# Will this change to a Trainium2 kernel pass its check?

The kernel runs 3 model parts in a row (fnetb, mingru, cerebras) on the 8 cores of one Trainium2 chip. It is written with Tile and Bass and kept as a source tree under src/, which a build step joins into one file. The check builds it, runs it in the instruction-level simulator with the race detector on, and compares the outputs with a reference. The source before the change passes.

## The change

~~~diff
--- a/src/cerebras/intake.py
+++ b/src/cerebras/intake.py
@@ -31,14 +31,14 @@
         c.holds(tick, mem["h_t"], c.bank[h], mem["cols"])
     c.holds(c.pe, *c.names("rows_in", "ident"), c.bank[0], c.bank[1])
     return {j: ready[j] for i in range(3) for j in (i, 6 + i, 3 + i, 9 + i)}
-def flip_others(core, counts):
+def flip_others(core, counts, ready):
     c, mem, out, bank = core, core.mem, core.mem["h_half"], core.bank[0][:, 0:384].rearrange("p (i t) -> p i t", i=6)
     wait(c.PE, c.dve, counts[0])
     wait(c.PE, c.act, counts[1])
     for i in range(6):
         ins = c.PE.matmul(bank[:, i, :], lhsT=mem["rows_in"][64:128, 128 * i : 128 * i + 128], rhs=mem["ident"][64:128, 64:128], start=True, stop=True)
     v = c.pe.by(ins)
-    wait(c.DVE, *c.act.now)
+    waits(c.DVE, ready.values())
     c.DVE.tensor_copy(out[:, :, 0:64], mem["h_t"][:, bass.ds(c.places.first[6], 6), :])
     wait(c.DVE, c.pe, v)
     columns = lambda name: mem["cols"][:, bass.ds(c.places.first[6] + c.columns.first[name], 6)].unsqueeze(2).broadcast_to([128, 6, 64])
--- a/src/cerebras/out.py
+++ b/src/cerebras/out.py
@@ -7,7 +7,7 @@
     wait(c.PE, c.pool, c.sliced)
     c.PE.matmul(out, lhsT=mem["ident"][:], rhs=mem["x_slice"][:], start=True, stop=False)
     c.PE.matmul(out, lhsT=mem["ones"][:], rhs=mem["o_bias"][:], start=False, stop=False)
-    warm(c, 12)
+    warm(c, 40)
     wait(c.PE, *c.links.mix.now)
     for head in range(12):
         g, i = divmod(head, 3)
--- a/src/cerebras/plan.py
+++ b/src/cerebras/plan.py
@@ -14,7 +14,7 @@
     "x_own": ("act", 37760, (128, 192), F32), "end_bias": ("act", 30368, (1, 192), BF),
     "x_slice": ("act", 30752, (128, 192), BF), "peak": ("act", 31136, (64, 16), F32), "y_own": ("act", 31200, (128, 192), BF),
     "wide_rows": ("act", 31584, (128, 1536), BF), "h2_t": ("act", 0, (128, 12, 128), BF), "hidden3": ("act", 3072, (128, 6, 128), BF),
-    "shares": ("act", 6144, (128, 1536), BF), "came": ("act", 9216, (128, 8, 192), BF),
+    "shares": ("act", 6144, (128, 1536), BF), "came": ("act", 26112, (128, 8, 192), BF),
 }
 def by_fours(source):
     return source.rearrange("b h s e -> (b h s e)").rearrange("(q p x) -> p q x", p=128, x=512)
--- a/src/common/shared.py
+++ b/src/common/shared.py
@@ -4,7 +4,7 @@
     "send": ("act", 12288, (128, 768), BF), "rows": ("act", 13824, (128, 768), BF), "keep": ("act", 15360, (128, 768), BF),
     **{f"recv{e}": ("act", 16896 + 1536 * e, (128, 768), BF) for e in range(4)},
     "stat": ("act", 39424, (128, 8), F32), "raw": ("act", 39456, (128, 12), F32), "spare": ("act", 39520, (128, 8), F32),
-    "recv4": ("act", 33120, (128, 768), BF), "own": ("act", 38528, (128, 2, 128), BF),
+    "recv4": ("act", 34656, (128, 768), BF), "own": ("act", 38528, (128, 2, 128), BF),
     "square_sums": ("act", 39552, (128, 2), F32), "diag": ("act", 13824, (128, 128), BF),
 }
 
--- a/src/plan.py
+++ b/src/plan.py
@@ -29,7 +29,7 @@
     deep, shallow = (lambda: core.stream.keep(DEEP)), (lambda: core.stream.keep(DEPTH))
     rows += [*gates[1:3], shallow, *gates[3:], *keys(2, 4), *y, *o, *keys(4, 7), deep, *gated[:2], *early(0, 2), *keys(7, 10), *gated[2:], shallow]
     rows += [*keys(10, 14), *gated_down, deep, *early(2, 8), shallow, *keys(14, 16), *later(8, 12), ("block sent",), *heads[:2], ("rows sent",)]
-    rows += [*heads[2:], *later(12, 16), *dense[:7]]
-    rows += [("mixed",), lambda: core.stream.cut_at(SHORT), *dense[7:9], ("summed",), lambda: core.stream.cut_at(RUN), *dense[9:]]
+    rows += [*heads[2:], *later(12, 16), *dense[:6]]
+    rows += [("mixed",), lambda: core.stream.cut_at(SHORT), *dense[6:8], ("summed",), lambda: core.stream.cut_at(RUN), *dense[8:]]
     core.stream.list(rows)
 
--- a/src/schedule.py
+++ b/src/schedule.py
@@ -131,7 +131,7 @@
     sums.send(c, 3, blocks.product(c, 0, counts), s=0)
     c.marks["block sent"] = c.sum_sent
     c.stream.pump()
-    c.keys.flip("adadadada")
+    c.keys.flip("adadadadadadad")
     return counts
 def hand_over(c, counts):
     summed = sums.receive(c, 3)
@@ -143,14 +143,13 @@
     wait(c.POOL, c.dve, d)
     row_in, stat_in = c.mem["row_in"], c.mem["stat_in"][:, 0:4]
     own, other = (lambda t: lambda r: t[64 * (r % 2) : 64 * (r % 2) + 64]), (lambda t: lambda r: t[64 - 64 * (r % 2) : 128 - 64 * (r % 2)])
-    c.links.fan_out(c.links.rows, (row_in[0:64], own(rows[:])))
-    c.marks["rows sent"] = c.pool, c.links.fan_out(c.links.others, (row_in[64:128], other(rows[:])))
+    c.marks["rows sent"] = c.pool, c.links.fan_out(c.links.rows, (row_in[0:64], own(rows[:])))
     c.stream.pump()
     counted = norm.stats(c, [rows[:, 0:384], rows[:, 384:768]], cerebras.EPS, True, [(c.act, a), (c.dve, d)], quick=True)
     wait(c.POOL, *counted[1])
     stat = c.mem["stat"][:, 0:4]
     c.links.fan_out(c.links.stats, (stat_in[0:64], own(stat)))
-    v = c.links.fan_out(c.links.others, (stat_in[64:128], other(stat)), await_=(c.links.rows, c.links.stats))
+    v = c.links.fan_out(c.links.others, (row_in[64:128], other(rows[:])), (stat_in[64:128], other(stat)), await_=(c.links.rows, c.links.stats))
     c.holds(c.pool, *c.names("rows", "row_in", "stat", "stat_in"))
     c.holds(c.dve, rows)
     return v
@@ -163,16 +162,16 @@
 def attention(c, arrived):
     mem = c.mem
     c.stream.pump()
-    c.keys.flip("adadadada")
+    c.keys.flip("adad")
     assert c.keys.n == BANKS
     c.stream.pump()
     normalized = intake.normalize(c, [(c.pool, arrived)], slice(0, 64))
-    warm(c, 24)
+    warm(c, 8)
     ready = intake.flip(c, normalized)
     normalized = intake.normalize(c, [c.links.others.now], slice(64, 128))
     warm(c, 6)
     q = heads.query(c, ready)
-    half = intake.flip_others(c, normalized)
+    half = intake.flip_others(c, normalized, ready)
     preload(c, F.Exp)
     scores.cached(c, c.keys, q, 0, 48)
     k = heads.key(c, half)
@@ -191,18 +190,19 @@
     preload(c, F.Sqrt)
     mix.exchange(c, mixed)
     c.stream.pump()
+def dense_part(c):
+    output.exchange(c, output.project(c))
+    c.stream.pump()
+    c.holds(c.pool, *c.parts[0])
     a, d = sums.send(c, 4, blocks.product(c, 1, c.gated))
     c.second_read = [(c.act, a), (c.dve, d)]
-def dense_part(c):
-    output.exchange(c, output.project(c))
+    c.stream.pump()
+    warm(c, 40)
+    ready = widen.flip(c, widen.normalize(c))
+    preload(c, F.Gelu_apprx_tanh)
     blocks.second(c)
-    c.stream.pump()
-    c.holds(c.pool, *c.parts[0])
     wait(c.POOL, *c.dve.now)
     send_rows(c, 1, lambda r: c.mem["keep" if r % 2 else "rows"][:])
-    warm(c, 90)
-    ready = widen.flip(c, widen.normalize(c))
-    preload(c, F.Gelu_apprx_tanh)
     warm(c, 12)
     dense.exchange(c, dense.shares(c, ready))
     c.holds(c.pool, *c.parts[1])
~~~

## Review

The diff moves came to act offset 26112 and recv4 to act offset 34656, so two tiles may now share bytes with live neighbours. This look opens src/cerebras/plan.py, which the diff edits. Which tiles lie at or around 26112 and 34656 in the act region, and what sizes do they have?

~~~text
$ cat -n src/cerebras/plan.py | sed -n '1,60p'
1	from src.common.arena import BF, F32
2	TENSORS = {
3	    "v_bias": ("const", 5440, (1, 384), BF), "o_bias": ("const", 6208, (1, 192), BF), "ones32": ("const", 6592, (128, 1), F32),
4	    "quarter": ("const", 6624, (128, 192), BF),
5	    "flipped_keys": ("keys", 0, (128, 192, 128), BF), "values": ("values", 0, (128, 48, 512), BF),
6	    "row_in": ("act", 16896, (128, 768), BF), "rows_in": ("act", 23040, (128, 768), BF), "stat_in": ("act", 39584, (128, 8), F32),
7	    "h_half": ("act", 10240, (128, 6, 128), BF), "gained": ("act", 1536, (128, 384), F32), "k_out": ("act", 11776, (128, 192), BF),
8	    "k_in": ("act", 18432, (128, 192), BF), "v_out": ("act", 23040, (128, 384), BF), "v_in": ("act", 21696, (64, 384), BF),
9	    "all_mix": ("act", 26112, (128, 8, 192), BF),
10	    "all_x": ("act", 18432, (128, 8, 102), F32), "x_sent": ("act", 29600, (128, 102), F32), "h_t": ("act", 3072, (128, 12, 64), BF), "q_t": ("act", 4608, (128, 192), BF),
11	    "k_t": ("act", 4992, (128, 192), BF), "qk": ("act", 5376, (128, 192), F32), "new_v": ("act", 36608, (64, 384), BF),
12	    "spread": ("act", 37376, (64, 3, 64), BF), "scores": ("act", 0, (128, 192), F32), "weights": ("act", 768, (64, 384), BF),
13	    "fourfold": ("act", 23040, (64, 3, 4, 128), BF), "weights_t": ("act", 34656, (128, 4, 192), BF), "mix_t": ("act", 36192, (128, 192), BF),
14	    "x_own": ("act", 37760, (128, 192), F32), "end_bias": ("act", 30368, (1, 192), BF),
15	    "x_slice": ("act", 30752, (128, 192), BF), "peak": ("act", 31136, (64, 16), F32), "y_own": ("act", 31200, (128, 192), BF),
16	    "wide_rows": ("act", 31584, (128, 1536), BF), "h2_t": ("act", 0, (128, 12, 128), BF), "hidden3": ("act", 3072, (128, 6, 128), BF),
17	    "shares": ("act", 6144, (128, 1536), BF), "came": ("act", 9216, (128, 8, 192), BF),
18	}
19	def by_fours(source):
20	    return source.rearrange("b h s e -> (b h s e)").rearrange("(q p x) -> p q x", p=128, x=512)
21	def keys(ins, first, last):
22	    source = by_fours(ins["cerebras_k_past"])
23	    return [(f"key{i}", source[:, 3 * i : 3 * i + 3, :], (128, 3, 512), 2) for i in range(first, last)]
24	def values(ins, tensor, first, last, key):
25	    source = by_fours(ins["cerebras_v_past"])
26	    return [(f"value{i}", source[:, 3 * i : 3 * i + 3, :], tensor, tensor[:, 3 * i : 3 * i + 3, :], key) for i in range(first, last)]
27	def heads(ins):
28	    chunks = lambda name, c: ins[f"cerebras_w_{name}"].rearrange("(k c p) d -> k p c d", p=128, c=c)
29	    return [(f"c{n}{k}", chunks(n, 2 * u)[k], (128, 2 * u, 384), u) for n, u in (("q", 2), ("k", 1), ("v", 1)) for k in range(3)]
30	def dense(ins):
31	    up = ins["cerebras_w_up"].rearrange("(k c p) d -> k p c d", p=128, c=2)
32	    down = ins["cerebras_w_down"]
33	    rows = [("co", ins["cerebras_w_o"].rearrange("(c p) d -> p c d", p=128), (128, 12, 192), 3)]
34	    return rows + [(f"cu{k}", up[k], (128, 2, 768), 2) for k in range(6)] + [(f"cd{k}", down[128 * k : 128 * k + 128, :], (128, 1536), 2) for k in range(6)]
~~~

The table gives all_mix the 3072 bytes from 26112, where the diff puts came, and weights_t the 1536 bytes from 34656, where it puts recv4; old recv4 at 33120 lay within wide_rows (31584 to 34656). This look opens src/schedule.py from the diff. In which order do the hand-over and attention use their tiles?

~~~text
$ cat -n src/schedule.py | sed -n '92,171p'
92	    c.keys.flip("aaaaaa")
93	    counted = finish.mean_square(c, kept, mingru.EPS)
94	    c.keys.flip("a")
95	    warm(c, 26)
96	    flipped = flip(c, mem["xt1"], [(c.dve, norm.diagonal(c, counted))], mem["keep"], mem["diag"], mingru.GAIN)
97	    c.keys.flip("dddd")
98	    ready = sums.share(c, 1, mem["xt1"], flipped)
99	    send_rows(c, 0, lambda r: mem["keep"][:])
100	    c.holds(c.dve, mem["keep"])
101	    c.holds(c.act, mem["keep"])
102	    preload(c, F.Sigmoid)
103	    gates.forget_and_feed(c, mem["xt1"], 0, ready[0])
104	    begun = sides.begin(c, mem["xt1"])
105	    gates.forget_and_feed(c, mem["xt1"], 1, ready[1])
106	    joined = carry.join(c, scan.ends(c))
107	    sided = sides.end(c, mem["xt1"], begun)
108	    carry.exchange(c, joined)
109	    c.stream.pump()
110	    c.late = Late(c.ACT, c.rank_on_act)
111	    prepared = trail.prepare(c, sided)
112	    c.keys.flip("aaaaaaaa")
113	    received = carry.receive(c)
114	    c.keys.flip("aaaaa")
115	    counts = trail.trail(c, carry.combine(c, received), prepared)
116	    c.stream.pump()
117	    product = lambda s: out.product(c, s, "go", 6, lambda f: (c.dve, counts[s, f]), "out_bias")
118	    sums.send(c, 2, product(1))
119	    preload(c, F.Sqrt)
120	    product(0)
121	def gated_part(c):
122	    mem = c.mem
123	    c.keys.flip("adada")
124	    summed = sums.receive(c, 2)
125	    c.stream.pump()
126	    wait(c.ACT, *c.rows_sent)
127	    ready = turn_over(c, 2, summed, mingru.EPS, False, mem["xt0"], mingru.MLP_GAIN, keep=mem["keep"], idle=16, function=F.Silu)
128	    counts = gated.up(c, mem["xt0"], ready)
129	    preload(c, F.Sqrt)
130	    c.stream.pump()
131	    sums.send(c, 3, blocks.product(c, 0, counts), s=0)
132	    c.marks["block sent"] = c.sum_sent
133	    c.stream.pump()
134	    c.keys.flip("adadadada")
135	    return counts
136	def hand_over(c, counts):
137	    summed = sums.receive(c, 3)
138	    rows = c.mem["rows"]
139	    a, d = sums.copy(c, 0, rows, [n for _, n in summed])
140	    c.gated = counts
141	    wait(c.POOL, *c.links.cast.now)
142	    wait(c.POOL, c.act, a)
143	    wait(c.POOL, c.dve, d)
144	    row_in, stat_in = c.mem["row_in"], c.mem["stat_in"][:, 0:4]
145	    own, other = (lambda t: lambda r: t[64 * (r % 2) : 64 * (r % 2) + 64]), (lambda t: lambda r: t[64 - 64 * (r % 2) : 128 - 64 * (r % 2)])
146	    c.links.fan_out(c.links.rows, (row_in[0:64], own(rows[:])))
147	    c.marks["rows sent"] = c.pool, c.links.fan_out(c.links.others, (row_in[64:128], other(rows[:])))
148	    c.stream.pump()
149	    counted = norm.stats(c, [rows[:, 0:384], rows[:, 384:768]], cerebras.EPS, True, [(c.act, a), (c.dve, d)], quick=True)
150	    wait(c.POOL, *counted[1])
151	    stat = c.mem["stat"][:, 0:4]
152	    c.links.fan_out(c.links.stats, (stat_in[0:64], own(stat)))
153	    v = c.links.fan_out(c.links.others, (stat_in[64:128], other(stat)), await_=(c.links.rows, c.links.stats))
154	    c.holds(c.pool, *c.names("rows", "row_in", "stat", "stat_in"))
155	    c.holds(c.dve, rows)
156	    return v
157	def residual(c):
158	    x_slice, row_in = c.mem["x_slice"], c.mem["row_in"]
159	    wait(c.POOL, *c.links.others.now)
160	    columns = lambda r, i: row_in[64 * i : 64 * i + 64, 192 * (r % 4) : 192 * (r % 4) + 192]
161	    c.sliced = c.links.put_in_order(c.links.slices, lambda h: x_slice[64 * h : 64 * h + 64, :], columns)
162	    c.holds(c.pool, row_in, x_slice)
163	def attention(c, arrived):
164	    mem = c.mem
165	    c.stream.pump()
166	    c.keys.flip("adadadada")
167	    assert c.keys.n == BANKS
168	    c.stream.pump()
169	    normalized = intake.normalize(c, [(c.pool, arrived)], slice(0, 64))
170	    warm(c, 24)
171	    ready = intake.flip(c, normalized)
~~~

The diff also reorders dense_part at the end of src/schedule.py and moves a send there from attention. This look reads the tail of that file. What stands between output.exchange, sums.send with index 4, blocks.second and dense.exchange before the change?

~~~text
$ cat -n src/schedule.py | sed -n '172,240p'
172	    normalized = intake.normalize(c, [c.links.others.now], slice(64, 128))
173	    warm(c, 6)
174	    q = heads.query(c, ready)
175	    half = intake.flip_others(c, normalized)
176	    preload(c, F.Exp)
177	    scores.cached(c, c.keys, q, 0, 48)
178	    k = heads.key(c, half)
179	    pair.send_key(c, k)
180	    residual(c)
181	    scores.cached(c, c.keys, q, 48, 160)
182	    multiplied = scores.multiply(c, q, pair.receive_key(c))
183	    scored = scores.cached(c, c.keys, q, 160, 192)
184	    new = scores.new(c, multiplied)
185	    c.stream.pump()
186	    scored = scores.copy(c, scored)
187	    shared = lambda: pair.send_value(c, heads.value(c))
188	    d, a, spread = weights.rows(c, scored, new, shared)
189	    ready = weights.columns(c, d, a)
190	    mixed = mix.whole(c, ready, spread, lambda: pair.receive_value(c))
191	    preload(c, F.Sqrt)
192	    mix.exchange(c, mixed)
193	    c.stream.pump()
194	    a, d = sums.send(c, 4, blocks.product(c, 1, c.gated))
195	    c.second_read = [(c.act, a), (c.dve, d)]
196	def dense_part(c):
197	    output.exchange(c, output.project(c))
198	    blocks.second(c)
199	    c.stream.pump()
200	    c.holds(c.pool, *c.parts[0])
201	    wait(c.POOL, *c.dve.now)
202	    send_rows(c, 1, lambda r: c.mem["keep" if r % 2 else "rows"][:])
203	    warm(c, 90)
204	    ready = widen.flip(c, widen.normalize(c))
205	    preload(c, F.Gelu_apprx_tanh)
206	    warm(c, 12)
207	    dense.exchange(c, dense.shares(c, ready))
208	    c.holds(c.pool, *c.parts[1])
209	    warm(c, 30)
210	    last.finish(c, dense.total(c), c.third)
~~~

The lines showed the sums.send with index 4 standing last in attention, then output.exchange, blocks.second, send_rows and widen; the change puts that sum after output.exchange, and blocks.second after widen.flip. This look follows blocks and the sums calls by name. Where are sums.send, sums.receive, second_read, recv4 and third set or read?

~~~text
$ grep -rnE 'def (product|second|send|receive|copy|share|put_in_order|fan_out|send_rows|warm|waits|wait|exchange|put|cast)\b|second_read|recv|c\.third|c\.parts|"came"|all_mix|weights_t|"rows"|"keep"|"wide_rows"|"send"' src
src/schedule.py:20:    c.parts = [[c.nc.dram_tensor(f"gather{i}{n}", [256, 768], BF) for n in range(4)] for i in (0, 1)]
src/schedule.py:21:    c.third = c.nc.dram_tensor("gather2", [128, 1536], BF)
src/schedule.py:28:    stores = [(wide(outs[i][256 * n : 256 * n + 256, :]), wide(part[:, :])) for i, parts in enumerate(c.parts) for n, part in enumerate(parts)]
src/schedule.py:29:    for some in (stores, [(outs[2][:, :], c.third[:, :])]):
src/schedule.py:36:def send_rows(c, i, mine):
src/schedule.py:37:    v = c.links.to_root(i, lambda r: c.parts[i][r // 2][128 * (r % 2) : 128 * (r % 2) + 128, :], mine)
src/schedule.py:39:    c.holds(c.pool, *c.names("keep", "rows"), *c.parts[i])
src/schedule.py:80:        flipped = flip(c, xt, [(c.dve, d), (c.act, a)], c.mem["rows"], c.mem["ident"], gain, bias)
src/schedule.py:96:    flipped = flip(c, mem["xt1"], [(c.dve, norm.diagonal(c, counted))], mem["keep"], mem["diag"], mingru.GAIN)
src/schedule.py:99:    send_rows(c, 0, lambda r: mem["keep"][:])
src/schedule.py:100:    c.holds(c.dve, mem["keep"])
src/schedule.py:101:    c.holds(c.act, mem["keep"])
src/schedule.py:127:    ready = turn_over(c, 2, summed, mingru.EPS, False, mem["xt0"], mingru.MLP_GAIN, keep=mem["keep"], idle=16, function=F.Silu)
src/schedule.py:138:    rows = c.mem["rows"]
src/schedule.py:154:    c.holds(c.pool, *c.names("rows", "row_in", "stat", "stat_in"))
src/schedule.py:195:    c.second_read = [(c.act, a), (c.dve, d)]
src/schedule.py:200:    c.holds(c.pool, *c.parts[0])
src/schedule.py:202:    send_rows(c, 1, lambda r: c.mem["keep" if r % 2 else "rows"][:])
src/schedule.py:208:    c.holds(c.pool, *c.parts[1])
src/schedule.py:210:    last.finish(c, dense.total(c), c.third)
src/common/sums.py:2:def product(core, s, terms):
src/common/sums.py:12:def copy(core, s, out, counts):
src/common/sums.py:21:def send(core, e, counts, s=1):
src/common/sums.py:22:    c, out, into = core, core.mem["send"], core.mem[f"recv{e}"]
src/common/sums.py:31:def receive(core, e):
src/common/sums.py:32:    c, counts, came = core, [], core.mem[f"recv{e}"]
src/common/sums.py:39:def share(core, e, xt, ready):
src/common/norm.py:68:    c, st, rows, n = core, core.mem["stat" + of], core.mem["rows" + of], pieces[0].shape[1]
src/common/shared.py:4:    "send": ("act", 12288, (128, 768), BF), "rows": ("act", 13824, (128, 768), BF), "keep": ("act", 15360, (128, 768), BF),
src/common/shared.py:5:    **{f"recv{e}": ("act", 16896 + 1536 * e, (128, 768), BF) for e in range(4)},
src/common/shared.py:7:    "recv4": ("act", 33120, (128, 768), BF), "own": ("act", 38528, (128, 2, 128), BF),
src/common/tick.py:15:def wait(eng, tick, value):
src/common/tick.py:19:def waits(eng, pairs):
src/common/consts.py:25:def put(core, tick, name, vector):
src/common/exchange.py:69:    def fan_out(self, arrived, *pieces, await_=()):
src/common/exchange.py:71:        def send(arm, rank):
src/common/exchange.py:79:    def put_in_order(self, arrived, theirs, mine):
src/common/ready.py:2:def warm(core, n):
src/fnetb/down.py:2:def product(core, s, xt, ready):
src/fnetb/columns.py:2:def product(core, s, ready):
(78 lines in all)
~~~

The grep pointed to src/common/sums.py:21-38 for sums.send, sums.receive and the recv tiles, and to src/common/exchange.py for fan_out. This look reads the first of them. What does sums.send wait for before the bytes of the peer's recv4 are written, and what does sums.receive wait for?

~~~text
$ cat -n src/common/sums.py | sed -n '1,60p'
1	from src.common.tick import wait
2	def product(core, s, terms):
3	    c, counts = core, []
4	    for h in (0, 1):
5	        for i, (lhsT, rhs, ready) in enumerate(terms):
6	            if ready:
7	                wait(c.PE, *ready)
8	            ins = c.PE.matmul(c.bank[2 * s + h][:, 0:384], lhsT=lhsT, rhs=rhs(h), start=i == 0, stop=i == len(terms) - 1)
9	        counts.append(c.pe.by(ins))
10	    c.holds(c.pe, c.bank[2 * s], c.bank[2 * s + 1])
11	    return counts
12	def copy(core, s, out, counts):
13	    c = core
14	    wait(c.ACT, c.pe, counts[0])
15	    a = c.act.by(c.ACT.copy(out[:, 0:384], c.bank[2 * s][:, 0:384]))
16	    wait(c.DVE, c.pe, counts[1])
17	    d = c.dve.by(c.DVE.tensor_copy(out[:, 384:768], c.bank[2 * s + 1][:, 0:384]))
18	    c.holds(c.act, out, c.bank[2 * s])
19	    c.holds(c.dve, out, c.bank[2 * s + 1])
20	    return a, d
21	def send(core, e, counts, s=1):
22	    c, out, into = core, core.mem["send"], core.mem[f"recv{e}"]
23	    for eng in (c.ACT, c.DVE):
24	        wait(eng, *c.links.sent.now)
25	    a, d = copy(c, s, out, counts)
26	    wait(c.POOL, c.act, a)
27	    wait(c.POOL, c.dve, d)
28	    c.sum_sent = c.pool, c.links.to_pair(c.links.pair[e], c.links.sent, into[:], out[:])
29	    c.holds(c.pool, into, out)
30	    return a, d
31	def receive(core, e):
32	    c, counts, came = core, [], core.mem[f"recv{e}"]
33	    wait(c.PE, *c.links.pair[e].now)
34	    for h in (0, 1):
35	        ins = c.PE.matmul(c.bank[h][:, 0:384], lhsT=c.mem["ident"][:], rhs=came[:, 384 * h : 384 * h + 384], start=False, stop=True, skip_group_check=True)
36	        counts.append((c.pe, c.pe.by(ins)))
37	    c.holds(c.pe, came, c.mem["ident"], c.bank[0], c.bank[1])
38	    return counts
39	def share(core, e, xt, ready):
40	    c = core
41	    for tick, n in ready:
42	        wait(c.POOL, tick, n)
43	    c.links.to_pair(c.links.shared[e], c.links.lent, xt[:, 1], xt[:, 0])
44	    c.holds(c.pool, xt)
45	    return [ready, [c.links.shared[e].now]]
~~~

The grep also placed fan_out, which the changed hunk of hand_over calls with two pieces at once, and put_in_order at src/common/exchange.py:69-79. This look reads that file. How does each link count arrivals, and what does await_ do?

~~~text
$ cat -n src/common/exchange.py | sed -n '20,99p'
20	        self.sent, self.lent, self.cast, self.read = (tick(n) for n in ("sent", "lent", "cast", "read"))
21	        self.pair, self.shared = ([tick(f"{n}{e}") for e in range(k)] for n, k in (("pair", 5), ("shared", 3)))
22	        self.ends, self.mix, self.x = (tick(n) for n in ("ends_in", "mix_in", "x_in"))
23	        self.shares = tick("shares_in")
24	        self.rows, self.stats, self.slices = (tick(n) for n in ("rows_in", "stats_in", "slices_in"))
25	        self.others, self.keys, self.news = (tick(n) for n in ("others_in", "keys_in", "news_in"))
26	        self.hello = tick("hello")
27	        self.root = [tick(f"root{i}") for i in range(3)]
28	        self.reads = dict.fromkeys(range(8), 0)
29	        self.waited = dict.fromkeys(range(8), 0)
30	    def to_pair(self, arrived, read, theirs, mine):
31	        c = self.core
32	        for arm in c.POOL.switch_core_id(n=ARMS):
33	            c.POOL.remote_dma(theirs, mine, arrived.sem, read.sem, **route(arm, arm.logical % 8 ^ 1))
34	        arrived.arrives(16)
35	        read.arrives(16)
36	        return c.pool.by(c.POOL.nop())
37	    def gather(self, arrived, theirs, mine, settle=True, pattern="R p f -> S p R f"):
38	        c, G = self.core, self.core.POOL
39	        G.remote_dma_broadcast_einops(theirs, mine, arrived.sem, self.cast.sem, repeat=pattern)
40	        self.cast.arrives(G.remote_dma_broadcast_local_sem_inc)
41	        arrived.arrives(16)
42	        if settle:
43	            wait(G, *self.cast.now)
44	        c.pool.by(G.nop())
45	    def deal(self, arrived, theirs, mine):
46	        c, G = self.core, self.core.POOL
47	        G.remote_dma_broadcast_einops(theirs, mine, arrived.sem, self.cast.sem, rearrange="R p (S f) -> S p R f")
48	        self.cast.arrives(G.remote_dma_broadcast_local_sem_inc)
49	        arrived.arrives(16)
50	        wait(G, *self.cast.now)
51	        c.pool.by(G.nop())
52	    def arms(self, send, landed=None, settle=True):
53	        c, after = self.core, dict(self.reads)
54	        for arm in c.POOL.switch_core_id(n=ARMS):
55	            rank = arm.logical % 8
56	            after[rank] = self.reads[rank] + send(arm, rank)
57	            if landed:
58	                if settle and after[rank] > self.waited[rank]:
59	                    c.POOL.wait_ge(self.read.sem, after[rank])
60	                landed(rank)
61	        self.reads = after
62	        if landed and settle:
63	            self.waited = dict(after)
64	        return c.pool.by(c.POOL.nop())
65	    def transfer(self, arm, rank, arrived, theirs, mine, by=route):
66	        to = by(arm, rank)
67	        self.core.POOL.remote_dma(theirs, mine, arrived.sem, self.read.sem, **to)
68	        return engines(to)
69	    def fan_out(self, arrived, *pieces, await_=()):
70	        G, transfer = self.core.POOL, self.transfer
71	        def send(arm, rank):
72	            to = range(rank, 8, 2) if rank < 2 else ()
73	            return sum(transfer(arm, r, arrived, theirs, mine(r), share_out) for theirs, mine in pieces for r in to)
74	        def landed(rank):
75	            for tick in await_:
76	                G.wait_ge(tick.sem, 8)
77	        arrived.arrives(8 * len(pieces))
78	        return self.arms(send, landed if await_ else None, settle=False)
79	    def put_in_order(self, arrived, theirs, mine):
80	        send = lambda arm, rank: sum(self.transfer(arm, rank, arrived, theirs(rank % 2 ^ i), mine(rank, i)) for i in (0, 1))
81	        return self.arms(send, lambda rank: self.core.POOL.wait_ge(arrived.sem, 32))
82	    def to_root(self, i, theirs, mine):
83	        G, arrived = self.core.POOL, self.root[i]
84	        send = lambda arm, rank: self.transfer(arm, 0, arrived, theirs(rank), mine(rank))
85	        return self.arms(send, lambda rank: G.wait_ge(arrived.sem, 96) if rank == 0 else None)
86	    def greet(self, after):
87	        c, t = self.core, self.core.mem["hello"]
88	        v = c.dve.by(c.DVE.memset(t[:, 0:8], 0.0))
89	        wait(c.POOL, c.dve, v)
90	        wait(c.POOL, *after)
91	        send = lambda arm, rank: self.transfer(arm, rank ^ 1, self.hello, t[:, 8:16], t[:, 0:8])
92	        self.arms(send, lambda rank: c.POOL.wait_ge(self.hello.sem, 16))
93	        c.holds(c.dve, t)
94	        c.holds(c.pool, t)
~~~

The lines showed a peer writing recv4 through POOL after copy of bank 2 and 3, sums.receive adding recv{e} into banks 0 and 1 after pair[e], and others counting 8 per piece, 16 in total both ways. This look greps src/mingru/blocks.py. Which banks, tiles and waits does it name?

~~~text
$ grep -rnE 'bank\[|wait\(|waits\(|keep|gated_down|def |import|hold|take|done|second_read|matmul' src/mingru/blocks.py
1:from concourse import bass, mybir
2:from src.common import sums
3:from src.common.tick import wait, waits
5:def mark_own(core):
8:    wait(c.DVE, c.dve, v)
10:    c.holds(c.dve, own, ident)
11:def product(core, b, counts):
17:    terms.append((mem["own"][:, b, :], lambda h: mem["keep"][:, 384 * h : 384 * h + 384], c.owned))
18:    done = sums.product(c, b, terms)
19:    c.holds(c.pe, *c.names("hidden", "own", "keep"))
22:    return done
23:def second(core):
25:    wait(c.DVE, *c.links.pair[4].now)
26:    waits(c.DVE, c.second_read)
27:    c.dve.by(c.DVE.tensor_tensor(mem["keep"][:], mem["send"][:], mem["recv4"][:], op=ADD))
28:    c.holds(c.dve, *c.names("keep", "send", "recv4"))
~~~

The previous lines showed blocks.second, whose place the diff changes, in src/mingru/blocks.py. This look lists the import lines under src, among them those of src/schedule.py for blocks, out, widen and dense, and definitions such as keep and pump. Which modules are they?

~~~text
$ grep -rnE '^from|^import|def second|def keep|def pump|def cut_at|def holds|def flip_others|def flip\(|BANKS =|DEEP|SHORT|RUN\b|def take|def list' src
src/main.py:1:from src.schedule import run
src/schedule.py:1:from concourse import mybir
src/schedule.py:2:from src import plan
src/schedule.py:3:from src.cerebras import config as cerebras, dense, finish as last, heads, intake, mix, out as output, pair, prepare, scores, weights, widen
src/schedule.py:4:from src.cerebras.keys import BANKS, Keys
src/schedule.py:5:from src.common import consts, norm, sums
src/schedule.py:6:from src.common.arena import BF
src/schedule.py:7:from src.common.core import Core
src/schedule.py:8:from src.common.flip import flip
src/schedule.py:9:from src.common.held import Late, Places, slots
src/schedule.py:10:from src.common.ready import preload, spare, warm
src/schedule.py:11:from src.common.tick import wait
src/schedule.py:12:from src.fnetb import angles, columns, config as fnetb, down, finish, tables, tokens, up
src/schedule.py:13:from src.mingru import blocks, carry, config as mingru, gates, out, scan, sides, trail, up as gated
src/common/sums.py:1:from src.common.tick import wait
src/common/flip.py:1:from concourse import mybir
src/common/flip.py:2:from src.common.tick import wait, waits
src/common/flip.py:11:def flip(core, xt, ready, rows, by, gain, bias=None):
src/common/norm.py:1:from concourse import mybir
src/common/norm.py:2:from src.common.consts import EPS
src/common/norm.py:3:from src.common.rsqrt import rsqrt
src/common/norm.py:4:from src.common.tick import wait
src/common/arena.py:1:from concourse import mybir
src/common/core.py:1:from src.common.arena import Arena
src/common/core.py:2:from src.common.columns import Columns
src/common/core.py:3:from src.common.exchange import Links
src/common/core.py:4:from src.common.stream import Stream
src/common/core.py:5:from src.common.tick import Tick
src/common/core.py:29:    def holds(self, tick, *tensors):
src/common/stream.py:1:from src.common.arena import REGION
src/common/stream.py:2:from src.common.tick import Tick, wait, waits
src/common/stream.py:3:UNIT, UNITS, DEPTH, DEEP = 1536, REGION["ring"][1] // 1536, 6, 9
src/common/stream.py:4:RUN, SHORT = 1536, 512
src/common/stream.py:23:        self.core, self.ticks = core, [Tick(core.tc, f"load{i}") for i in range(DEEP)]
src/common/stream.py:25:        self.flown, self.run, self.depth = [], RUN, DEPTH
src/common/stream.py:27:    def list(self, rows):
src/common/stream.py:40:    def cut_at(self, run):
src/common/stream.py:42:    def keep(self, depth):
src/common/stream.py:44:    def pump(self):
src/common/stream.py:65:            tick = self.ticks[len(self.flown) % DEEP]
(165 lines in all)
~~~

The grep showed blocks.second waiting on DVE for pair[4] and second_read, so that the counts of copy come before it reads send and overwrites keep; other imports point to src/common/stream.py. The diff lists fewer dense rows before mixed while product 1 leaves gated_down unread for longer. How does the ring wait for slots and marks?

~~~text
$ cat -n src/common/stream.py | sed -n '1,80p'
1	from src.common.arena import REGION
2	from src.common.tick import Tick, wait, waits
3	UNIT, UNITS, DEPTH, DEEP = 1536, REGION["ring"][1] // 1536, 6, 9
4	RUN, SHORT = 1536, 512
5	PART = 2048
6	def cut(out, source, most):
7	    shape = out.shape
8	    n, d = (1, shape[1]) if len(shape) == 2 else shape[1:]
9	    run = most if 2 * d > most else None
10	    if len(shape) == 2:
11	        k = -(-2 * d // PART)
12	        return [(out[:, i * d // k : (i + 1) * d // k], source[:, i * d // k : (i + 1) * d // k], run) for i in range(k)]
13	    if run:
14	        return [(out[:, i, :], source[:, i, :], run) for i in range(n)]
15	    step = -(-n // -(-2 * n * d // PART))
16	    return [(out[:, i : min(i + step, n), :], source[:, i : min(i + step, n), :], None) for i in range(0, n, step)]
17	class Load:
18	    def __init__(self, name, source, shape, units, at):
19	        self.name, self.source, self.shape, self.units, self.at = name, source, shape, units, at
20	        self.tensor, self.landed, self.freed = None, [], None
21	class Stream:
22	    def __init__(self, core):
23	        self.core, self.ticks = core, [Tick(core.tc, f"load{i}") for i in range(DEEP)]
24	        self.rows, self.loads, self.by_name, self.next, self.head, self.issued = [], [], {}, 0, 0, 0
25	        self.flown, self.run, self.depth = [], RUN, DEPTH
26	        self.placed = {}
27	    def list(self, rows):
28	        for row in rows:
29	            if callable(row) or len(row) != 4:
30	                self.rows.append(row)
31	                continue
32	            name, source, shape, units = row
33	            if self.head % UNITS + units > UNITS:
34	                self.head += UNITS - self.head % UNITS
35	            load = Load(name, source, shape, units, self.head)
36	            self.head += units
37	            self.rows.append(load)
38	            self.loads.append(load)
39	            self.by_name[name] = load
40	    def cut_at(self, run):
41	        self.run = run
42	    def keep(self, depth):
43	        self.depth = depth
44	    def pump(self):
45	        while self.next < len(self.rows) and self.write(self.rows[self.next]):
46	            self.next += 1
47	    def write(self, row):
48	        c = self.core
49	        if isinstance(row, Load):
50	            return self.ring_load(row)
51	        if callable(row):
52	            row()
53	            return True
54	        if len(row) == 1:
55	            if row[0] in c.marks:
56	                wait(c.SP, *c.marks[row[0]])
57	            return row[0] in c.marks
58	        if row[4] not in c.free:
59	            return False
60	        self.placed[row[0]] = self.fly(row[3], row[1], row[2], c.free[row[4]])
61	        return True
62	    def fly(self, out, source, tensor, free):
63	        c, raised = self.core, []
64	        for to, piece, run in cut(out, source, self.run):
65	            tick = self.ticks[len(self.flown) % DEEP]
66	            if len(self.flown) >= self.depth:
67	                wait(c.SP, *self.flown[-self.depth])
68	            waits(c.SP, free)
69	            self.flown.append((tick, tick.by(c.SP.dma_start(out=to, in_=piece, max_dma_last_dim=run), 16)))
70	            raised.append(self.flown[-1])
71	            c.holds(tick, tensor)
72	        return raised
73	    def ring_load(self, load):
74	        c, i = self.core, self.issued
75	        over = [x for x in self.loads[:i] if x.at < load.at + load.units - UNITS and x.at + x.units > load.at - UNITS]
76	        if any(x.freed is None for x in over):
77	            return False
78	        load.tensor = c.mem.place(load.name, "ring", load.at % UNITS * UNIT, load.shape)
79	        load.landed = self.fly(load.tensor[:], load.source, load.tensor, [(c.pe, max(x.freed for x in over))] if over else [])
80	        self.issued += 1
~~~

The stream lines showed that a ring load is refused while an overlapped load is unfreed; the old source also pumped before product 1, so co was placed before gated_down was freed, likely harmless. product 1 writes banks 2 and 3 after output.project. Which banks does output use, and which waits stand beside them?

~~~text
$ grep -rnE 'bank|marks\[|wait\(c\.PE|waits\(c\.PE|c\.holds\(c\.(dve|act|pe), ' src/cerebras/out.py
5:    c, mem, out = core, core.mem, core.bank[0][:, 0:192]
7:    wait(c.PE, c.pool, c.sliced)
11:    wait(c.PE, *c.links.mix.now)
18:    c.holds(c.pe, *c.names("ident", "x_slice", "ones", "o_bias", "all_mix"), c.bank[0])
22:    out = c.bank[0][:, 0:192]
26:    c.marks["summed"] = c.dve, v
30:    c.holds(c.dve, x, mem["x_own"], c.bank[0])
~~~

The diff replaces the DVE wait on all of ACT in flip_others by waits on ready. This look reads src/cerebras/intake.py from the diff. Which engines write h_t and cols, does ready carry every one of them, and is waits imported there?

~~~text
$ cat -n src/cerebras/intake.py | sed -n '1,60p'
1	from concourse import bass, mybir
2	from src.common.flip import gained
3	from src.common.tick import wait, waits
4	from src.cerebras.config import BIAS, GAIN
5	A, IDENTITY = mybir.AluOpType, mybir.ActivationFunctionType.Identity
6	def normalize(core, arrived, at):
7	    c, (x, rows, st) = core, (t[at] for t in core.names("row_in", "rows_in", "stat_in"))
8	    for eng in (c.DVE, c.ACT):
9	        waits(eng, arrived)
10	    a = c.act.by(c.ACT.activation(rows[:, 512:768], x[:, 512:768], IDENTITY, bias=st[:, 3:4], scale=st[:, 2:3]))
11	    d = c.dve.by(c.DVE.tensor_scalar(rows[:, 0:512], x[:, 0:512], st[:, 0:1], st[:, 2:3], op0=A.subtract, op1=A.mult))
12	    for tick in (c.dve, c.act):
13	        c.holds(tick, *c.names("row_in", "rows_in", "stat_in"))
14	    return d, a
15	def flip(core, counts):
16	    c, mem, ready = core, core.mem, {}
17	    wait(c.PE, c.dve, counts[0])
18	    wait(c.PE, c.act, counts[1])
19	    flipped = []
20	    for h in (0, 1):
21	        for i in range(3):
22	            at = 128 * (3 * h + i)
23	            ins = c.PE.matmul(c.bank[h][:, 64 * i : 64 * i + 64], lhsT=mem["rows_in"][0:64, at : at + 128], rhs=mem["ident"][0:64, 0:64], start=True, stop=True)
24	        flipped.append(c.pe.by(ins))
25	    for h, eng, tick in ((0, c.DVE, c.dve), (1, c.ACT, c.act)):
26	        wait(eng, c.pe, flipped[h])
27	        for i in range(3):
28	            for j in (3 * h + i, 6 + 3 * h + i):
29	                ins = gained(c, h, mem["h_t"][:, j, :], c.bank[h][:, 64 * i : 64 * i + 64], c.columns.col(GAIN, j), c.columns.col(BIAS, j))
30	                ready[j] = (tick, tick.by(ins))
31	        c.holds(tick, mem["h_t"], c.bank[h], mem["cols"])
32	    c.holds(c.pe, *c.names("rows_in", "ident"), c.bank[0], c.bank[1])
33	    return {j: ready[j] for i in range(3) for j in (i, 6 + i, 3 + i, 9 + i)}
34	def flip_others(core, counts):
35	    c, mem, out, bank = core, core.mem, core.mem["h_half"], core.bank[0][:, 0:384].rearrange("p (i t) -> p i t", i=6)
36	    wait(c.PE, c.dve, counts[0])
37	    wait(c.PE, c.act, counts[1])
38	    for i in range(6):
39	        ins = c.PE.matmul(bank[:, i, :], lhsT=mem["rows_in"][64:128, 128 * i : 128 * i + 128], rhs=mem["ident"][64:128, 64:128], start=True, stop=True)
40	    v = c.pe.by(ins)
41	    wait(c.DVE, *c.act.now)
42	    c.DVE.tensor_copy(out[:, :, 0:64], mem["h_t"][:, bass.ds(c.places.first[6], 6), :])
43	    wait(c.DVE, c.pe, v)
44	    columns = lambda name: mem["cols"][:, bass.ds(c.places.first[6] + c.columns.first[name], 6)].unsqueeze(2).broadcast_to([128, 6, 64])
45	    scaled = mem["gained"][:].rearrange("p (i t) -> p i t", i=6)
46	    w = c.dve.by(c.DVE.tensor_tensor(scaled, bank, columns(GAIN), op=A.mult))
47	    wait(c.DVE, c.dve, w)
48	    w = c.dve.by(c.DVE.tensor_tensor(out[:, :, 64:128], scaled, columns(BIAS), op=A.add))
49	    c.holds(c.pe, *c.names("rows_in", "ident"), c.bank[0])
50	    c.holds(c.dve, *c.names("h_t", "h_half", "gained", "cols"), c.bank[0])
51	    return w
~~~

The lines showed ready naming all twelve h_t writers and waits imported, and the earlier grep showed src/cerebras/out.py naming bank 0 alone, so product 1 clashes with no bank named there. Open points include tile hidden, read later by product 1, and the shared bytes of recv4 and came. Where does hidden lie, and which waits on mix and x order the overwriting?

~~~text
$ grep -rnE '"hidden"|\("act", (1[89]|2[0-9]|3[4-6])[0-9]{3}|weights_t|"all_mix"|"all_x"|"came"|links\.(x|mix|shares)\b|REGION =|bank\[[23]\]' src
src/common/arena.py:3:REGION = {"const": (0, 7168), "keys": (7168, 49152), "values": (56320, 49152), "ring": (105472, 67584), "act": (173056, 39744)}
src/common/shared.py:3:    "xt0": ("act", 0, (128, 2, 6, 128), BF), "xt1": ("act", 3072, (128, 2, 6, 128), BF), "hidden": ("act", 6144, (128, 12, 256), BF),
src/fnetb/down.py:12:            ins = mm(out, mem["hidden"][:, f, at], w[f // 2][:, f % 2, columns], start=f == 0, stop=s == 1 and f == 11)
src/fnetb/down.py:19:    c.holds(c.pe, mem["hidden"], c.bank[2 * s], c.bank[2 * s + 1])
src/fnetb/plan.py:7:    "wide": ("values", LATER + 9216, (128, 768), F32), "gain_row": ("act", 23040, (1, 768), BF), "bias_row": ("act", 24576, (1, 768), BF),
src/fnetb/up.py:8:    c, hidden, done = core, core.mem["hidden"], ([], [])
src/mingru/trail.py:20:            ins = V.scalar_tensor_tensor(mem["hidden"][:, f, at], mem["product"][:, f, at], mem["carry"][:, s, f : f + 1], mem["state"][:, f, at], op0=A.mult, op1=A.add)
src/mingru/trail.py:22:    c.holds(c.dve, *c.names("product", "state", "carry", "hidden"))
src/mingru/plan.py:10:    "step_t": ("act", 35680, (12, 128), F32), "steps_t": ("act", 31584, (96, 2, 128), F32), "picked": ("act", 32608, (96, 128), F32), "opened": ("act", 3072, (128, 2, 256), BF),
src/mingru/up.py:22:            ins = c.DVE.tensor_tensor(mem["hidden"][:, 2 * p : 2 * p + 2, bass.ds(c.slots[0][slot], 128)], two(bank[:, 256:512]), two(mem["opened"][:, r, :]), op=A.mult)
src/mingru/up.py:28:    c.holds(c.dve, mem["opened"], mem["hidden"])
src/mingru/blocks.py:16:        terms.append((mem["hidden"][:, f, 128 * b : 128 * b + 128], rhs, (c.dve, counts[f // 2, 1])))
src/mingru/blocks.py:19:    c.holds(c.pe, *c.names("hidden", "own", "keep"))
src/mingru/out.py:7:        terms.append((mem["hidden"][:, f, at], lambda h, f=f: w[f // 2][:, f % 2, 384 * h : 384 * h + 384], ready(f)))
src/mingru/out.py:13:    c.holds(c.pe, mem["hidden"])
src/cerebras/mix.py:20:                lhsT, rhs = mem["values"][:, q, 128 * s : 128 * s + 128], mem["weights_t"][:, s, 4 * q : 4 * q + 4]
src/cerebras/mix.py:26:    c.holds(c.pe, *c.names("new_v", "spread", "values", "weights_t"), out)
src/cerebras/mix.py:34:    c.links.gather(c.links.mix, mem["all_mix"][:], mem["mix_t"][:], settle=False)
src/cerebras/mix.py:35:    c.holds(c.pool, mem["mix_t"], mem["all_mix"])
src/cerebras/widen.py:7:    c, mem, x, rows = core, core.mem, core.mem["all_x"], core.mem["wide_rows"]
src/cerebras/widen.py:9:        wait(eng, *c.links.x.now)
src/cerebras/plan.py:6:    "row_in": ("act", 16896, (128, 768), BF), "rows_in": ("act", 23040, (128, 768), BF), "stat_in": ("act", 39584, (128, 8), F32),
src/cerebras/plan.py:8:    "k_in": ("act", 18432, (128, 192), BF), "v_out": ("act", 23040, (128, 384), BF), "v_in": ("act", 21696, (64, 384), BF),
src/cerebras/plan.py:9:    "all_mix": ("act", 26112, (128, 8, 192), BF),
src/cerebras/plan.py:10:    "all_x": ("act", 18432, (128, 8, 102), F32), "x_sent": ("act", 29600, (128, 102), F32), "h_t": ("act", 3072, (128, 12, 64), BF), "q_t": ("act", 4608, (128, 192), BF),
src/cerebras/plan.py:11:    "k_t": ("act", 4992, (128, 192), BF), "qk": ("act", 5376, (128, 192), F32), "new_v": ("act", 36608, (64, 384), BF),
src/cerebras/plan.py:13:    "fourfold": ("act", 23040, (64, 3, 4, 128), BF), "weights_t": ("act", 34656, (128, 4, 192), BF), "mix_t": ("act", 36192, (128, 192), BF),
src/cerebras/plan.py:17:    "shares": ("act", 6144, (128, 1536), BF), "came": ("act", 9216, (128, 8, 192), BF),
src/cerebras/dense.py:51:    c.links.deal(c.links.shares, c.mem["came"][:], out[:])
src/cerebras/dense.py:52:    c.holds(c.pool, out, c.mem["came"])
src/cerebras/dense.py:58:    wait(c.PE, *c.links.shares.now)
src/cerebras/dense.py:60:        ins = c.PE.matmul(out, lhsT=mem["ident"][:], rhs=mem["came"][:, r, :], start=False, stop=r == 7)
src/cerebras/dense.py:61:    c.holds(c.pe, *c.names("ones", "end_bias", "ident", "came"), bank)
src/cerebras/weights.py:12:        ins = c.PE.transpose(c.bank[3][0:64, 128 * i : 128 * i + 128], lhsT, mem["ident32"][:])
src/cerebras/weights.py:15:    r = softmax.exponentials(c, c.bank[3][0:64, 0:384], c.bank[2][0:64, 0:3], mem["weights"], peak, ready, SCALE)
src/cerebras/weights.py:31:    c.holds(c.pe, *c.names("scores", "ident32"), c.bank[3])
src/cerebras/weights.py:32:    c.holds(c.act, mem["weights"], peak, out, c.bank[3])
src/cerebras/weights.py:33:    c.holds(c.dve, mem["weights"], peak, out, *c.names("spread", "ident"), c.bank[2], c.bank[3])
src/cerebras/weights.py:40:    for half, bank in enumerate((c.bank[0], c.bank[3])):
src/cerebras/weights.py:46:        out = mem["weights_t"][:, 2 * half : 2 * half + 2, :]
(61 lines in all)
~~~

The last lines showed hidden at 6144, 6144 bytes long (12 times 256 times 2), so old came at 9216 overlapped it and the move avoids that; all_x starts at 18432, clear of it. widen waits on x, and mix and shares go by gather and deal. Banks in widen.flip and Keys.flip were not read and stay open. What does the check say?

## Verdict

1. The change delays product 1 and sums.send 4 past output.exchange, delays blocks.second past widen.flip, moves recv4 and came, joins two fan_outs and narrows a wait.
2. recv4 (34656 to 36192) takes the bytes of weights_t. The peer's PE waits for mix (out.py:11) before product 1, whose copies precede the send (sums.py:25-28). That this implies the local weights_t reads are done rests on mix.py:20-34, read in part; likely ordered. Old recv4 overlapped wide_rows.
3. came takes the bytes of all_mix. Its sender waits for x (widen.py:9), likely sent after the all_mix reads. Old came overlapped hidden (6144 to 12288), which product 1 now reads later.
4. Output uses bank 0, product 1 banks 2 and 3. The banks of widen.flip and warm were not read: open, likely ordered by the normalize work that follows the copies.
5. blocks.second waits for pair[4] and second_read (blocks.py:25-26), and send_rows for DVE.
6. others counts 8 per piece (exchange.py:77), 16 in total both ways.
7. ready holds all twelve h_t writes (intake.py:27-33), so the DVE copy stays ordered.
8. The ring was already pumped before product 1 freed gated_down, so co likely has its slot. The two changed flip strings still total 18 letters; Keys.flip was not read: open.
9. The overwriting of weights_t weighs most, and likely comes out ordered.

Forecast: passes.

## The check

~~~text
tile_stack_fnetb_mingru_cerebras.py: 53 modules, 1889 lines
Relative error of output 0 in the simulator: 3.646e-03
Relative error of output 1 in the simulator: 6.559e-03
Relative error of output 2 in the simulator: 7.595e-03
1 passed
~~~

## What the pass rests on

The check passed with the changed kernel. The diff moves recv4 off wide_rows, while the delayed blocks.second reads it after widen.flip and a peer may write it earlier. This look reads widen, named in the last grep. Which engines write wide_rows, how much of it, and behind which waits?

~~~text
$ cat -n src/cerebras/widen.py | sed -n '1,50p'
1	from src.common import norm
2	from src.common.arena import BF
3	from src.common.flip import gained
4	from src.common.tick import wait
5	from src.cerebras.config import EPS, MLP_BIAS, MLP_GAIN
6	def normalize(core):
7	    c, mem, x, rows = core, core.mem, core.mem["all_x"], core.mem["wide_rows"]
8	    for eng in (c.DVE, c.ACT):
9	        wait(eng, *c.links.x.now)
10	    ready = norm.aggregate(c, x[:, :, 96:102], EPS, True, quick=True)
11	    wait(c.ACT, *ready[1])
12	    wait(c.DVE, *ready[0])
13	    ready = []
14	    for j, (scale, tick) in enumerate([(norm.on_dve, c.dve)] * 3 + [(norm.on_act, c.act)]):
15	        to = rows[:, 384 * j : 384 * j + 384].rearrange("p (r d) -> p r d", r=2)
16	        ready.append((tick, scale(c, to, x[:, 2 * j : 2 * j + 2, 0:96].bitcast(BF), True)))
17	    for tick in (c.dve, c.act):
18	        c.holds(tick, x, rows, mem["stat"])
19	    return ready
20	def flip(core, ready):
21	    c, mem, flipped, came = core, core.mem, {}, {}
22	    for j in (0, 3, 1, 2):
23	        wait(c.PE, *ready[j])
24	        for i in range(3):
25	            at = 384 * j + 128 * i
26	            ins = c.PE.matmul(c.bank[j][:, 128 * i : 128 * i + 128], lhsT=mem["wide_rows"][:, at : at + 128], rhs=mem["ident"][:], start=True, stop=True)
27	        flipped[j] = c.pe.by(ins)
28	    for j in (0, 3, 1, 2):
29	        eng, tick = (c.ACT, c.act) if j >= 2 else (c.DVE, c.dve)
30	        wait(eng, c.pe, flipped[j])
31	        for i in range(3):
32	            k = 3 * j + i
33	            ins = gained(c, j >= 2, mem["h2_t"][:, k, :], c.bank[j][:, 128 * i : 128 * i + 128], c.columns.col(MLP_GAIN, k), c.columns.col(MLP_BIAS, k))
34	            came[k] = (tick, tick.by(ins))
35	        c.holds(tick, mem["h2_t"], mem["cols"], c.bank[j])
36	    c.holds(c.pe, *c.names("wide_rows", "ident"), *c.bank[0:4])
37	    return {k: came[k] for pair in zip((9, 10, 11, 6, 7, 8), range(6)) for k in pair}
~~~

The diff also moves came off the bytes of hidden, and the grep showed hidden read in src/mingru/blocks.py by product at line 16. This look reads that file. Does blocks.second order anything with wide_rows?

~~~text
$ cat -n src/mingru/blocks.py | sed -n '1,30p'
1	from concourse import bass, mybir
2	from src.common import sums
3	from src.common.tick import wait, waits
4	ADD = mybir.AluOpType.add
5	def mark_own(core):
6	    c, own, ident = core, core.mem["own"], core.mem["ident"]
7	    v = c.dve.by(c.DVE.memset(own[:], 0.0))
8	    wait(c.DVE, c.dve, v)
9	    c.dve.by(c.DVE.tensor_copy(own[:].rearrange("p b t -> p (b t)")[:, bass.ds(c.slots[0][0], 128)], ident[:]))
10	    c.holds(c.dve, own, ident)
11	def product(core, b, counts):
12	    c, mem = core, core.mem
13	    w, terms = c.stream.use(*(f"md{k}" for k in range(4))), []
14	    for f in range(8):
15	        rhs = lambda h, f=f: w[f // 2][:, f % 2, 384 * h : 384 * h + 384]
16	        terms.append((mem["hidden"][:, f, 128 * b : 128 * b + 128], rhs, (c.dve, counts[f // 2, 1])))
17	    terms.append((mem["own"][:, b, :], lambda h: mem["keep"][:, 384 * h : 384 * h + 384], c.owned))
18	    done = sums.product(c, b, terms)
19	    c.holds(c.pe, *c.names("hidden", "own", "keep"))
20	    if b:
21	        c.stream.free(*(f"md{k}" for k in range(4)))
22	    return done
23	def second(core):
24	    c, mem = core, core.mem
25	    wait(c.DVE, *c.links.pair[4].now)
26	    waits(c.DVE, c.second_read)
27	    c.dve.by(c.DVE.tensor_tensor(mem["keep"][:], mem["send"][:], mem["recv4"][:], op=ADD))
28	    c.holds(c.dve, *c.names("keep", "send", "recv4"))
~~~

The listing of widen showed DVE and ACT writing wide_rows after the waits for x and for the counts from norm.aggregate; within bytes 33120 to 34656 DVE writes columns 768 to 1151 and ACT 1152 to 1535, with no wait on pair[4] in widen. src/common/core.py imports Arena from src/common/arena.py. Does placing overlapping tiles there create tile slots or releases that order or refuse the overlap at the build?

~~~text
$ cat -n src/common/arena.py | sed -n '1,50p'
1	from concourse import mybir
2	BF, F32 = mybir.dt.bfloat16, mybir.dt.float32
3	REGION = {"const": (0, 7168), "keys": (7168, 49152), "values": (56320, 49152), "ring": (105472, 67584), "act": (173056, 39744)}
4	END = 212800
5	class Arena:
6	    def __init__(self, nc):
7	        self.nc, self.base = nc, -(-nc.sbuf_base // 32) * 32
8	        nc.alloc_sbuf_tensor("arena", [128, END], mybir.dt.uint8)
9	        self.banks = [nc.alloc_psum_tensor(f"bank{i}", [128, 512], F32) for i in range(8)]
10	        self.at = {}
11	    def place(self, name, region, offset, shape, dtype=BF):
12	        start, size = REGION[region]
13	        n = 2 if dtype == BF else 4
14	        for d in shape[1:]:
15	            n *= d
16	        assert offset + n <= size, (name, offset + n, size)
17	        assert offset % 32 == 0, name
18	        t = self.nc.alloc_sbuf_tensor_at(name, list(shape), dtype, offset=self.base + start + offset)
19	        self.at[name] = t
20	        return t
21	    def plan(self, table):
22	        for name, row in table.items():
23	            self.place(name, *row)
24	    def __getitem__(self, name):
25	        return self.at[name]
~~~

src/common/core.py holds the definition of holds at line 29 that the earlier grep printed. This look reads it. Does holds only record a count for ring and region reuse, or does it add waits that order tiles sharing bytes?

~~~text
$ cat -n src/common/core.py | sed -n '1,60p'
1	from src.common.arena import Arena
2	from src.common.columns import Columns
3	from src.common.exchange import Links
4	from src.common.stream import Stream
5	from src.common.tick import Tick
6	class Core:
7	    def __init__(self, tc, ins, outs):
8	        self.tc, self.nc, self.ins, self.outs = tc, tc.nc, ins, outs
9	        nc = tc.nc
10	        self.PE, self.ACT, self.DVE, self.POOL, self.SP = nc.tensor, nc.scalar, nc.vector, nc.gpsimd, nc.sync
11	        self.pe, self.act, self.dve, self.pool = (Tick(tc, n) for n in ("pe", "act", "dve", "pool"))
12	        self.first, self.early, self.small, self.last = (Tick(tc, n) for n in ("first", "early", "small", "last"))
13	        self.table = [Tick(tc, f"table{i}") for i in range(7)]
14	        self.mem = Arena(nc)
15	        self.bank = self.mem.banks
16	        self.columns = Columns(self)
17	        self.stream = Stream(self)
18	        self.links = Links(self)
19	        self.listed = [self.pe, self.act, self.dve, self.pool, self.first, self.early, self.small, self.last]
20	        self.listed += self.table + self.stream.ticks
21	        self.together = [self.first, self.early, self.small, self.last, *self.table]
22	        self.free = {}
23	        self.marks = {}
24	        self.evacuated = [[] for _ in range(8)]
25	        self.kept = 0
26	        self.held = {}
27	    def section(self, name):
28	        return Section(self, name)
29	    def holds(self, tick, *tensors):
30	        assert tick.n > tick.base, tick.name
31	        self.held.update({(id(t), tick.name): (tick, tick.n, t) for t in tensors})
32	    def names(self, *names):
33	        return [self.mem[n] for n in names]
34	class Section:
35	    def __init__(self, core, name):
36	        self.core, self.name = core, name
37	    def __enter__(self):
38	        c = self.core
39	        for t in c.listed:
40	            t.base, t.seen = t.n, {}
41	        self.done, c.held = {}, {}
42	        self.ctx = c.tc.tile_critical(name=self.name, done=self.done)
43	        return self.ctx.__enter__()
44	    def __exit__(self, *error):
45	        c = self.core
46	        for tick, n, t in c.held.values():
47	            n = tick.n if tick in c.together else n
48	            self.done.setdefault((tick.sem, n - tick.base), []).append(t[:])
49	        for t in c.listed:
50	            if t.n > t.base:
51	                self.done.setdefault((t.sem, t.n - t.base), [])
52	        return self.ctx.__exit__(*error)
~~~

The lines showed that Arena places tiles at fixed offsets and that holds records counts, and neither adds a wait for overlapping tiles. Putting recv4 back at 33120, the offset in the diff, makes it share columns 768 to 1535 of wide_rows while blocks.second reads it late. Does the run show a race or a bad read?

The move of recv4 to 34656 keeps the peer's half sum off wide_rows (31584 to 34656) until the delayed blocks.second reads it. At 33120 the peer's remote DMA writes the bytes of wide_rows columns 768 to 1535, which DVE and ACT write after waiting for x, while the wait for pair[4] comes only in blocks.second, after widen.flip. Nothing read orders the DMA with those writes, so the race detector should report a race.

~~~diff
--- a/src/common/shared.py
+++ b/src/common/shared.py
@@ -4,7 +4,7 @@
     "send": ("act", 12288, (128, 768), BF), "rows": ("act", 13824, (128, 768), BF), "keep": ("act", 15360, (128, 768), BF),
     **{f"recv{e}": ("act", 16896 + 1536 * e, (128, 768), BF) for e in range(4)},
     "stat": ("act", 39424, (128, 8), F32), "raw": ("act", 39456, (128, 12), F32), "spare": ("act", 39520, (128, 8), F32),
-    "recv4": ("act", 34656, (128, 768), BF), "own": ("act", 38528, (128, 2, 128), BF),
+    "recv4": ("act", 33120, (128, 768), BF), "own": ("act", 38528, (128, 2, 128), BF),
     "square_sums": ("act", 39552, (128, 2), F32), "diag": ("act", 13824, (128, 128), BF),
 }
 
~~~

Data race: the run likely ends with a RaceCondition between the peer's remote DMA into recv4 and the DVE or ACT write of wide_rows; a bad read in blocks.second is the less likely outcome.

~~~text
tile_stack_fnetb_mingru_cerebras.py: 53 modules, 1889 lines
E   concourse.bass_interp.WorkerRaceCondition: Worker process crashed during simulation: 5 (exit code 1), 8 (exit code 1)
E   Worker 5 raised bass_rust.RaceCondition: Multi-core race on timed_kernel/wide_rows_182: prior op issued by core 5, current op issued by core 4 (detected on core 4)
E   WRITE(timed_kernel/wide_rows_182) without proper synchronization with prior op WRITE(timed_kernel/recv4_115) that updates pair4 to 16, but this WRITE only waited on pair4 >= 0.
E   Prior Instruction I-8190 :  PL RemoteDMAHostgenTriggerAnt out=[dt.bfloat16@timed_kernel/recv4_115_set:[[768, 128], [1, 768]]] in=[dt.bfloat16@timed_kernel/send_105_set:[[768, 128], [1, 768]]] local_sem_update=SyncUpdate(sync_type='semaphore', id=125, ant_name='sent', update_mode='sem-add-imm', update_value=16, update_reg=None) dma_engine_masks=[65535] alu_ops=[0] n_srcs=[1] n_dsts=[1] dst_core_ids=[2] dst_routing_ids=[0] dst_write_sems=[133] dst_write_sem_names=['pair4'] src_core_ids=[256] src_read_sems=[256] src_read_sem_names=['']  layer=timed_kernel
E   Current Instruction I-8486 : ACT Activation wait:S[dve]>=172 out=[dt.bfloat16@timed_kernel/wide_rows_182_set+1152:[[1536, 128], [1, 384]]] in=[dt.bfloat16@timed_kernel/all_x_164_set+1224:[[1632, 128], [204, 2], [1, 192]], dt.float32@timed_kernel/stat_112_set+3:[[8, 128], [1, 1]], dt.float32@timed_kernel/stat_112_set+2:[[8, 128], [1, 1]], 0] func=ActivationFunctionType.Identity  update:S[act]++1 layer=timed_kernel
E   Prior WRITE AP: PhysicalAccessPattern(ap=[[768, 128], [1, 768]], offset=0, dtype=dt.bfloat16, dynamic_ap_info=None, memref='timed_kernel/recv4_115', memsetref='timed_kernel/recv4_115_set', shape_register=None, bass_ap=None)
E   Current WRITE AP: PhysicalAccessPattern(ap=[[1536, 128], [1, 384]], offset=1152, dtype=dt.bfloat16, dynamic_ap_info=None, memref='timed_kernel/wide_rows_182', memsetref='timed_kernel/wide_rows_182_set', shape_register=None, bass_ap=None)
E   Shadow view of prior WRITE:2178
E   Shadow view of current WRITE:2186
E   Prior Instruction Traceback:
E     File "test_sim_stack_fnetb_mingru_cerebras.py", line 1161, in test_tile_stack_fnetb_mingru_cerebras
E       _rtest()
E     File "test_sim_stack_fnetb_mingru_cerebras.py", line 867, in test_tile_stack_fnetb_mingru_cerebras
E       _ret = tile_stack_fnetb_mingru_cerebras_kernel(tc, ins, outs)
E     File "src/main.py:17, in tile_stack_fnetb_mingru_cerebras_kernel
E       schedule__run(tc, ins, outs)
E     File "src/schedule.py:26, in schedule__run
E       schedule__dense_part(c)
E     File "src/schedule.py:197, in schedule__dense_part
E       a, d = common_sums__send(c, 4, mingru_blocks__product(c, 1, c.gated))
E     File "src/common/sums.py:28, in common_sums__send
E       c.sum_sent = c.pool, c.links.to_pair(c.links.pair[e], c.links.sent, into[:], out[:])
E     File "src/common/exchange.py:33, in to_pair
E       c.POOL.remote_dma(theirs, mine, arrived.sem, read.sem, **common_exchange__route(arm, arm.logical % 8 ^ 1))
E   Current Instruction Traceback:
E     File "test_sim_stack_fnetb_mingru_cerebras.py", line 1161, in test_tile_stack_fnetb_mingru_cerebras
E       _rtest()
E     File "test_sim_stack_fnetb_mingru_cerebras.py", line 867, in test_tile_stack_fnetb_mingru_cerebras
E       _ret = tile_stack_fnetb_mingru_cerebras_kernel(tc, ins, outs)
E     File "src/main.py:17, in tile_stack_fnetb_mingru_cerebras_kernel
E       schedule__run(tc, ins, outs)
E     File "src/schedule.py:26, in schedule__run
E       schedule__dense_part(c)
E     File "src/schedule.py:201, in schedule__dense_part
E       ready = cerebras_widen__flip(c, cerebras_widen__normalize(c))
E     File "src/cerebras/widen.py:16, in cerebras_widen__normalize
E       ready.append((tick, scale(c, to, x[:, 2 * j : 2 * j + 2, 0:96].bitcast(common_arena__BF), True)))
E     File "src/common/norm.py:60, in common_norm__on_act
E       return c.act.by(c.ACT.activation(out, piece, common_norm__IDENTITY, bias=st[:, 3:4] if centred else 0.0, scale=st[:, 2:3]))
E   caused by RuntimeError: in instruction I-8486: OpDebugInfo(OpDebugInfoData { op_name: None, tensorizer_id: None, filename: Some("tile_stack_fnetb_mingru_cerebras.py"), lineno: Some(1102), bass_funcname: Some("common_norm__on_act"), kernel_name: Some("test_tile_stack_fnetb_mingru_cerebras:timed_kernel"), 
E   (The other workers' errors are in this exception's `raised`, and on stderr.)
1 failed
~~~

## Why

In src/schedule.py the changed dense_part runs widen.normalize and widen.flip before blocks.second, which holds the DVE wait on pair[4]. The local writes of wide_rows (31584 to 34656) therefore no longer come after that wait for the peer's DMA into recv4. src/common/shared.py moves recv4 to 34656, just past those bytes, and the check passed. With only recv4 put back at 33120, the run ended in a RaceCondition: the ACT write of wide_rows had waited only for pair4 >= 0, while the DMA raised it to 16. The runs do not isolate the other edits, such as the move of came or the new wait in flip_others.

In these versions, recv4 and wide_rows on shared bytes held with the pair[4] wait of blocks.second placed before widen.normalize and raced with it placed after, where separate bytes held.

Read before the verdict: src/cerebras/plan.py:1-60, src/schedule.py:92-171, src/schedule.py:172-240, src/common/sums.py:1-60, src/common/exchange.py:20-99, src/common/stream.py:1-80, src/cerebras/intake.py:1-60.
